# Will this change to a Trainium2 kernel pass its check?

The kernel runs 3 model parts in a row (unet, mamba780, pythia1b) on the 8 cores of one Trainium2 chip. It is written with Tile and Bass and kept as a source tree under src/, which a build step joins into one file. The check builds it, runs it in the instruction-level simulator with the race detector on, and compares the outputs with a reference. The source before the change passes.

## The change

~~~diff
--- a/src/mamba/conv.py
+++ b/src/mamba/conv.py
@@ -27,13 +27,12 @@
     pe, s = k.pe, k.sb
     pe.wait_ge(k.sem("mc.dv"), 2)
     for j in range(4):
-        for q in range(3):
-            at = LEFT - 3 + j + 128 * q
-            mm = pe.matmul(bank[32 * q : 32 * q + 32, 0:128], s["dpg"][:, j], s["uS"][:, 0, at : at + 128], start=(j == 0), stop=(j == 3), tile_position=(0, 32 * q))
+        at = LEFT - 3 + j
+        mm = pe.matmul(bank[0:32, 0:384], s["dpg"][:, j], s["uS"][:, 0, at : at + 384], start=(j == 0), stop=(j == 3), tile_position=(0, 0))
     mm.then_inc(k.sem("mc.pe"), 1)
 def share_send(k, bank):
     s, a, v, ac, dv = k.sb, k.act, k.dve, k.sem("mc.ac"), k.sem("mc.dv")
-    x, e, m = bank[0:96, 0:128], s["pga"][:], s["pgm"][:]
+    x, e, m = bank[0:32, 0:384], s["pga"][:], s["pgm"][:]
     a.wait_ge(k.sem("mc.pe"), 1)
     a.activation(e, x, ACT.Abs).then_inc(ac, 1)
     a.wait_ge(ac, 1)
@@ -48,5 +47,5 @@
     v.tensor_tensor(s["pgs"][:], x, m, ALU.mult).then_inc(dv, 1)
     k.pool.wait_ge(dv, 4)
     for b, name in enumerate(("putT", "getT")):
-        to_all(k, s[name][:], s["pgs"][b : 6 * SHARE : 2, :], "R (j c) t -> S (R c) (j t)", k.sem("mq.in"), k.sem("mg.l"), j=3)
+        to_all(k, s[name][:], s["pgs"][b : 2 * SHARE : 2, :], "R c t -> S (R c) t", k.sem("mq.in"), k.sem("mg.l"))
 
--- a/src/mamba/plan.py
+++ b/src/mamba/plan.py
@@ -19,10 +19,11 @@
 PLAN += pack("UA", 19456, [("wcol", (P, 10), BF), ("pick", (P, 112), BF)])
 PLAN += pack("UA", 2560, [("xrow", (LAST, CH), BF), ("xres", (P, 12, LAST), BF)])
 PLAN += pack("MA", 0, [("sq", (P, CHUNKS, 384), BF)])
+PLAN += pack("MA", 0, [("pga", (32, 384), F32), ("pgm", (32, 384), F32), ("pgs", (32, 384), BF)])
 PLAN += pack("MA", 0, [("sz", (P, 3, MINE), BF), ("mg", (P, 3, MINE), BF), ("gT", (P, 3, 384), BF), ("sqj", (P, MINE), BF)])
 PLAN += pack("MA", 7680, [("Rb", (P, 384), F32), ("uS", (P, 4, 392), BF), ("valT", (P, 3, 384), BF), ("putT", (P, 384), BF), ("getT", (P, 384), BF)])
 PLAN += pack("MA", 16992, [
-    ("dg", (P, 12, 128), BF), ("dpg", (P, 4, 32), BF), ("pga", (96, 128), F32), ("pgm", (96, 128), F32), ("pgs", (96, 128), BF), ("dskip", (P, 3, 128), BF),
+    ("dg", (P, 12, 128), BF), ("dpg", (P, 4, 32), BF), ("dskip", (P, 3, 128), BF),
     ("mvrow", (17, 128), BF), ("trow", (4, 512), BF), ("tpg", (4, 2 * SHARE), BF), ("brow3", (1, 18), BF), ("gcol", (P, 17), F32), ("tapc", (P, 16), F32), ("b18", (P, 18), F32), ("skc", (P, 3), F32), ("rst", (P, 3), F32),
     ("dx", (P, 18), F32), ("dl", (P, 18), F32), ("dt", (P, 18), F32), ("da", (P, 18), F32), ("na", (P, 6), F32), ("nrl", (P, 18), F32),
     ("tot", (P, 18), F32), ("er", (P, 18), F32), ("de", (P, 18), F32), ("et", (P, 18), F32), ("ssq", (P, 3), F32),
~~~

## Review

Which regions and offsets does src/mamba/plan.py give to pga, pgm, pgs, sq, sz, mg, gT and the tiles around them?

~~~text
$ cat -n src/mamba/plan.py | sed -n '1,60p'
1	from concourse import bass
2	from src.common.arena import pack
3	from src.common.kernel import BF, F32, P
4	from src.mamba.config import CH, CHUNKS, EXTRA, HEADS, INNER, LAST, MINE, ROWS, SHARE, STATE
5	from src.unet.plan import LOADS as UNET_LOADS
6	KC = CHUNKS + EXTRA
7	PLAN = pack("CONST", 4096, [("tri", (P, 128), F32), ("ones_f", (P, 128), F32), ("mask4", (P, 512), BF), ("mask_f", (P, 512), F32)])
8	PLAN += pack("MW", 0, [("wu", (P, KC, MINE), BF), ("wz", (P, KC, MINE), BF), ("wpg", (P, KC, 2 * SHARE), BF), ("wpi", (P, CHUNKS, 2 * SHARE), BF), ("wdt", (P, KC, HEADS), BF)])
9	PLAN += pack("CONST", 1632, [("tri_bf", (P, 128), BF), ("dah", (P, 18), BF), ("dal", (P, 18), BF), ("gT24", (P, 3, 32), BF)])
10	PLAN += pack("MO", 0, [("wor", (P, 3, CH), BF)])
11	PLAN += pack("UG", 0, [("rx", (ROWS, 3, CH), BF), ("r24", (96, 2, CH), BF), ("link", (P, 384), BF), ("put2", (P, 2, 128), BF), ("pb", (P, 2, CH), BF),
12	                       ("ssg24", (LAST, 8), F32), ("ssr", (96, 8, 3), F32)])
13	PLAN += pack("UG", 9216, [("yb", (P, 3, 512), BF)])
14	PLAN += pack("UG", 15360, [("p24", (96, 512), BF)])
15	PLAN += pack("MA", 7680, [("rb", (P, 3, CH), BF)])
16	PLAN += pack("UA", 6400, [
17	    ("E", (P, 18, 128), BF), ("vald", (P, 3, MINE), BF), ("vald2", (P, 2, MINE), BF), ("S1", (P, MINE), BF), ("S2", (P, MINE), BF),
18	    ("ysum", (P, 2, MINE), F32)])
19	PLAN += pack("UA", 19456, [("wcol", (P, 10), BF), ("pick", (P, 112), BF)])
20	PLAN += pack("UA", 2560, [("xrow", (LAST, CH), BF), ("xres", (P, 12, LAST), BF)])
21	PLAN += pack("MA", 0, [("sq", (P, CHUNKS, 384), BF)])
22	PLAN += pack("MA", 0, [("sz", (P, 3, MINE), BF), ("mg", (P, 3, MINE), BF), ("gT", (P, 3, 384), BF), ("sqj", (P, MINE), BF)])
23	PLAN += pack("MA", 7680, [("Rb", (P, 384), F32), ("uS", (P, 4, 392), BF), ("valT", (P, 3, 384), BF), ("putT", (P, 384), BF), ("getT", (P, 384), BF)])
24	PLAN += pack("MA", 16992, [
25	    ("dg", (P, 12, 128), BF), ("dpg", (P, 4, 32), BF), ("pga", (96, 128), F32), ("pgm", (96, 128), F32), ("pgs", (96, 128), BF), ("dskip", (P, 3, 128), BF),
26	    ("mvrow", (17, 128), BF), ("trow", (4, 512), BF), ("tpg", (4, 2 * SHARE), BF), ("brow3", (1, 18), BF), ("gcol", (P, 17), F32), ("tapc", (P, 16), F32), ("b18", (P, 18), F32), ("skc", (P, 3), F32), ("rst", (P, 3), F32),
27	    ("dx", (P, 18), F32), ("dl", (P, 18), F32), ("dt", (P, 18), F32), ("da", (P, 18), F32), ("na", (P, 6), F32), ("nrl", (P, 18), F32),
28	    ("tot", (P, 18), F32), ("er", (P, 18), F32), ("de", (P, 18), F32), ("et", (P, 18), F32), ("ssq", (P, 3), F32),
29	    ("rs", (96, 3), F32), ("rs24", (24, 1), F32), ("pickx", (P, 112), F32),
30	    ("f2", (P, 12), F32), ("f3", (P, 6), F32)])
31	PLAN += pack("UG", 12288, [("pb2", (P, CH), BF)])
32	PLAN += pack("MA", 16992, [("rxs", (96, 3, 512), BF), ("vald3", (P, MINE), BF)])
33	FIRST = UNET_LOADS
34	L_U, L_UX, L_KP, L_Z, L_ZX, L_O = range(FIRST, FIRST + 6)
35	LOADS = FIRST + 6
36	def _rows(dst, src):
37	    by = src.rearrange("(r q) n -> r q n", q=160)
38	    return [(dst[:, 0:8], src.rearrange("(r q) n -> q r n", q=160)[0:128])] + [(dst[:, 8 + h], by[:, 128 + h : 160 : 2]) for h in range(2)]
39	def _extra(dst, src):
40	    last = src[1408:1440].rearrange("(c h) n -> c h n", h=2)
41	    return [(dst[:, 10], src[1280:1408]), (dst[0:96, 11], src[1440:1536]), (dst[0:16, 12:14], last)]
42	def loads(k):
43	    mine = k.ins["mamba780_w_u"][:, bass.ds(k.rank(k.sp) * MINE, MINE)]
44	    return [[_rows(dst, src[0:1280]), _extra(dst, src)] for dst, src in ((k.sb["wu"], mine), (k.sb["wz"], k.ins["mamba780_w_z"]))]
45	def shared(k, eng, x):
46	    return [x[:, bass.ds(k.rank(eng) * SHARE + at, SHARE)] for at in (INNER, INNER + STATE)]
47	def shared_loads(k):
48	    out = []
49	    for b, src in enumerate(shared(k, k.pool, k.ins["mamba780_w_u"])):
50	        dst = k.sb["wpg"][:, :, SHARE * b : SHARE * b + SHARE]
51	        out += _rows(dst, src[0:1280]) + _extra(dst, src)
52	    return out
53	def dt_loads(k):
54	    dst, src = k.sb["wdt"], k.ins["mamba780_w_dt"]
55	    return _rows(dst, src[0:1280]) + _extra(dst, src)
56	def output_loads(k):
57	    by = k.ins["mamba780_w_o"].rearrange("(m p) n -> p m n", p=128)
58	    return [[(k.sb["wor"][:, m], by[:, m]) for m in range(3)]]
59	def vectors(k):
60	    s, ins = k.sb, {x: k.ins[f"mamba780_{x}"] for x in ("g_a", "taps", "dt_bias", "a_log", "skip", "g_o")}
~~~

The lines show the plan: pga, pgm and pgs would occupy MA from 0, where sq and sz, mg, gT also lie. Hazards: overlap with sq, shifted MA offsets after 16992, dv and ac counts, PSUM shape. Where are sq, sz, mg, gT, sqj and the pg tiles used?

~~~text
$ grep -rnE '"(sq|sz|mg|gT|sqj|pga|pgm|pgs|putT|getT)"|MINE =|SHARE =|CHUNKS =|INNER =' src
src/mamba/norm.py:7:    y, sq = k.sb["yT"], k.sb["sq"]
src/mamba/norm.py:21:            mm = pe.matmul(bank[:, i : i + 1], s["sq"][:, ch, 128 * i : 128 * i + 128], s["wcol"][:, ch : ch + 1], start=(ch == 0), stop=(ch == 9))
src/mamba/config.py:3:MINE = HEADS * HEAD
src/mamba/config.py:6:CHUNKS = 10
src/mamba/config.py:9:SHARE = STATE // 8
src/mamba/rows.py:44:        mm = pe.matmul(bank[:], s["gT"][:, m, 128 * i : 128 * i + 128], s["wor"][:, m, 512 * n : 512 * n + 512], start=(m == 0), stop=(m == 2))
src/mamba/gate.py:7:    k.act.activation(k.sb["sz"][:, c], bank[:, 0:MINE], ACT.Silu, scale=k.sb["rst"][:, c : c + 1]).then_inc(k.sem("mg.ac"), 1)
src/mamba/gate.py:18:    v.tensor_tensor(s["mg"][:, c], y, s["sz"][:, c], ALU.mult).then_inc(k.sem("mg.out"), 1)
src/mamba/gate.py:22:    a.activation(s["sqj"][:], s["mg"][:, c], ACT.Square, accum_out=s["ssq"][:, c : c + 1]).then_inc(k.sem("mg.sq"), 1)
src/mamba/gate.py:27:    turn_blocks(k, zip(columns(b, 3), columns(s["mg"][:, c], 3))).then_inc(k.sem("mg.pe"), 1)
src/mamba/gate.py:33:    v.tensor_tensor(s["gT"][:, :, 128 * c : 128 * c + 128], src, gain.to_broadcast([128, 3, 128]), ALU.mult).then_inc(k.sem("mg.t"), 1)
src/mamba/plan.py:21:PLAN += pack("MA", 0, [("sq", (P, CHUNKS, 384), BF)])
src/mamba/plan.py:22:PLAN += pack("MA", 0, [("sz", (P, 3, MINE), BF), ("mg", (P, 3, MINE), BF), ("gT", (P, 3, 384), BF), ("sqj", (P, MINE), BF)])
src/mamba/plan.py:23:PLAN += pack("MA", 7680, [("Rb", (P, 384), F32), ("uS", (P, 4, 392), BF), ("valT", (P, 3, 384), BF), ("putT", (P, 384), BF), ("getT", (P, 384), BF)])
src/mamba/plan.py:25:    ("dg", (P, 12, 128), BF), ("dpg", (P, 4, 32), BF), ("pga", (96, 128), F32), ("pgm", (96, 128), F32), ("pgs", (96, 128), BF), ("dskip", (P, 3, 128), BF),
src/mamba/conv.py:36:    x, e, m = bank[0:96, 0:128], s["pga"][:], s["pgm"][:]
src/mamba/conv.py:48:    v.tensor_tensor(s["pgs"][:], x, m, ALU.mult).then_inc(dv, 1)
src/mamba/conv.py:50:    for b, name in enumerate(("putT", "getT")):
src/mamba/conv.py:51:        to_all(k, s[name][:], s["pgs"][b : 6 * SHARE : 2, :], "R (j c) t -> S (R c) (j t)", k.sem("mq.in"), k.sem("mg.l"), j=3)
src/mamba/ssd.py:15:        mm = pe.matmul(bank[:, t], s["putT"][:, t], s["getT"][:, t])
src/mamba/ssd.py:36:        mm = pe.transpose(b5[:, 512 + 128 * c : 640 + 128 * c], s["putT"][:, 128 * c : 128 * c + 128], eye[:])
src/mamba/ssd.py:77:    k.pe.matmul(bank[:, 0:MINE], k.sb["getT"][:, 128 * c : 128 * c + 128], k.sb[f"S{c}"][:]).then_inc(k.sem("ms.pe"), 1)
src/pythia/config.py:2:CHUNKS = CH // 128
src/unet/config.py:2:MINE = CH // 8
src/unet/config.py:3:CHUNKS = 10
~~~

The grep placed sq in src/mamba/norm.py. What do its lines show of the writes and reads of sq, and of the semaphores they raise?

~~~text
$ cat -n src/mamba/norm.py | sed -n '1,60p'
1	from src.common.exchange import arrival
2	from src.common.kernel import ACT, ALU
3	from src.mamba.config import CH, CHUNKS, EPS
4	GATHER = 4
5	SPLIT = (("mn.sqd", range(0, 7)), ("mn.sqa", range(7, 10)))
6	def squares(k):
7	    y, sq = k.sb["yT"], k.sb["sq"]
8	    for eng in (k.dve, k.act):
9	        for piece, value in (("A", 48), ("F", 96), ("B", 48)):
10	            eng.wait_ge(arrival(k, GATHER, piece), value)
11	    for ch in SPLIT[0][1]:
12	        k.dve.tensor_tensor(sq[:, ch], y[:, ch], y[:, ch], ALU.mult).then_inc(k.sem("mn.sqd"), 1)
13	    for ch in SPLIT[1][1]:
14	        k.act.activation(sq[:, ch], y[:, ch], ACT.Square).then_inc(k.sem("mn.sqa"), 1)
15	def sums(k, bank):
16	    s, pe, v, tp, dv = k.sb, k.pe, k.dve, k.sem("mn.pe"), k.sem("mn.dv")
17	    for name, chunks in SPLIT:
18	        pe.wait_ge(k.sem(name), len(chunks))
19	    for i in range(3):
20	        for ch in range(CHUNKS):
21	            mm = pe.matmul(bank[:, i : i + 1], s["sq"][:, ch, 128 * i : 128 * i + 128], s["wcol"][:, ch : ch + 1], start=(ch == 0), stop=(ch == 9))
22	    mm.then_inc(tp, 1)
23	    v.wait_ge(tp, 1)
24	    v.tensor_scalar(s["rst"][:], bank[:, 0:3], 1.0 / CH, EPS, ALU.mult, ALU.add).then_inc(dv, 1)
25	    a, ac, rst = k.act, k.sem("mn.ac"), s["rst"][:]
26	    a.wait_ge(dv, 1)
27	    a.activation(rst, rst, ACT.Ln).then_inc(ac, 1)
28	    a.wait_ge(ac, 1)
29	    a.activation(rst, rst, ACT.Exp, scale=-0.5).then_inc(ac, 1)
30	def spread(k, bank):
31	    s, pe, tp = k.sb, k.pe, k.sem("mn.pe")
32	    pe.wait_ge(k.sem("mn.ac"), 2)
33	    for i in range(3):
34	        mm = pe.matmul(bank[:, 128 * i : 128 * i + 128], s["rst"][:, i : i + 1].to_broadcast([128, 128]), s["eye"][:])
35	    mm.then_inc(tp, 1)
36	    k.dve.wait_ge(tp, 2)
37	    k.dve.tensor_copy(s["Rb"][:], bank[:, 0:384]).then_inc(k.sem("mn.dv"), 1)
~~~

The change moves arithmetic in share and share_send of src/mamba/conv.py. Where are these functions, and those of gate and norm, called, and in which file is their order set?

~~~text
$ grep -rnE 'share_send|conv\.|gate\.|norm\.|mc\.(dv|ac|pe)|def to_all|def pack' src
src/mamba/conv.py:9:    k.dve.memset(k.sb["uS"][:, :, 0:LEFT], 0.0).then_inc(k.sem("mc.dv"), 1)
src/mamba/conv.py:14:    v.tensor_tensor(k.sb["uS"][:, x, LEFT : LEFT + 384], k.ps[BANK[x]][:, 0:384], k.sb["Rb"][:], ALU.mult).then_inc(k.sem("mc.dv"), 1)
src/mamba/conv.py:17:    pe.wait_ge(k.sem("mc.dv"), 4 + x)
src/mamba/conv.py:21:    mm.then_inc(k.sem("mc.pe"), 1)
src/mamba/conv.py:24:    a.wait_ge(k.sem("mc.pe"), 1 + x)
src/mamba/conv.py:25:    a.activation(s["valT"][:, x - 1], k.ps[BANK[x]][:, 0:384], ACT.Silu).then_inc(k.sem("mc.ac"), 1)
src/mamba/conv.py:28:    pe.wait_ge(k.sem("mc.dv"), 2)
src/mamba/conv.py:33:    mm.then_inc(k.sem("mc.pe"), 1)
src/mamba/conv.py:34:def share_send(k, bank):
src/mamba/conv.py:35:    s, a, v, ac, dv = k.sb, k.act, k.dve, k.sem("mc.ac"), k.sem("mc.dv")
src/mamba/conv.py:37:    a.wait_ge(k.sem("mc.pe"), 1)
src/mamba/ssd.py:27:    pe.wait_ge(k.sem("mc.ac"), 7)
src/schedule.py:25:    conv.block1(k)
src/schedule.py:30:    conv.convolve1(k)
src/schedule.py:33:    conv.block2(k)
src/schedule.py:39:    conv.convolve2(k)
src/schedule.py:42:    conv.block3(k)
src/schedule.py:53:    conv.send(k, 3, "gB")
src/schedule.py:69:    norm.squares(k)
src/schedule.py:74:        norm.sums(k, b[7])
src/schedule.py:77:    norm.spread(k, b[6])
src/schedule.py:78:    m_conv.pad(k)
src/schedule.py:79:    m_conv.scale(k, 0)
src/schedule.py:82:    m_conv.share(k, b[2])
src/schedule.py:83:    m_conv.share_send(k, b[2])
src/schedule.py:88:        m_conv.scale(k, x)
src/schedule.py:95:    m_conv.scale(k, 3)
src/schedule.py:101:        m_conv.taps(k, x)
src/schedule.py:102:        m_conv.activate(k, x)
src/schedule.py:108:    gate.silu(k, 2, b[6])
src/schedule.py:119:    gate.gate(k, 2, b[1])
src/schedule.py:122:    gate.turn(k, 2, b[6])
src/schedule.py:129:    gate.silu(k, 1, b[3])
src/schedule.py:131:    gate.gate(k, 1, b[5])
src/schedule.py:134:    gate.silu(k, 0, b[6])
src/schedule.py:135:    gate.turn(k, 1, b[3])
src/schedule.py:136:    gate.gate(k, 0, b[4])
src/schedule.py:141:    gate.turn(k, 0, b[6])
src/schedule.py:159:    p_norm.mean(k, b[6][:, 312:336])
src/schedule.py:163:    p_norm.variance(k, b[6][:, 336:360])
(44 lines in all)
~~~

The grep named src/schedule.py: norm.squares at 69, share at 82, share_send at 83 and gate.silu from 108. Which engine order lies between sq and the pg tiles?

~~~text
$ cat -n src/schedule.py | sed -n '55,134p'
55	    p_prep.keys(k, range(0, 3), (k.ps[4], k.ps[5]), k.ps[7])
56	    prep.gains(k)
57	    warm(k, 3, k.ps[7])
58	    output.project(k)
59	    prep.late_gains(k)
60	    p_prep.columns(k, k.ps[6])
61	    p_prep.keys(k, range(3, 6), (k.ps[0], k.ps[1]), k.ps[7])
62	def mamba_stream(k, y0):
63	    after_gather(k, 4, k.sp)
64	    stream.issue(k, pythia.L_VP, pythia.values(k) + pythia.up(k, 0) + pythia.up(k, 1))
65	    output.own_rows(k, y0)
66	def mamba_layer(k, y0):
67	    b = k.ps
68	    k.pe.wait_ge(k.sem("pk.ac"), 6)
69	    norm.squares(k)
70	    output.turn_rows(k, b[5])
71	    def aside(k):
72	        proj.dt(k, b[0])
73	        proj.group(k, b[1])
74	        norm.sums(k, b[7])
75	    proj.first(k, b[3], aside)
76	    decay.steps(k, b[0])
77	    norm.spread(k, b[6])
78	    m_conv.pad(k)
79	    m_conv.scale(k, 0)
80	    proj.channels(k, b[4], 128)
81	    decay.cumulate(k, b[0])
82	    m_conv.share(k, b[2])
83	    m_conv.share_send(k, b[2])
84	    decay.fades(k, 0, b[7], "mn.dv", 1)
85	    decay.fades(k, 1, b[0], "md.dv", 8)
86	    decay.fades(k, 2, b[6], "mn.dv", 2)
87	    for x in (1, 2):
88	        m_conv.scale(k, x)
89	    decay.fades(k, 3, b[7], "mf.ac", 4)
90	    decay.fades(k, 4, b[0], "mf.ac", 8)
91	    decay.factors(k)
92	    load_table(k, SILU)
93	    k.pe.wait_ge(k.sem("un.y"), 4)
94	    proj.channels(k, b[5], 256)
95	    m_conv.scale(k, 3)
96	    rows.residual(k)
97	    output.send_rows(k, y0)
98	    stream.issue_by(k.pool, k.sem("w.qkv"), pythia.attention(k, "kv"))
99	    rows.repeat(k)
100	    for x in (1, 2, 3):
101	        m_conv.taps(k, x)
102	        m_conv.activate(k, x)
103	    k.pe.wait_ge(k.sem("mf.ac"), 16)
104	    ssd.link(k, b[7])
105	    ssd.turn(k)
106	    ssd.values(k)
107	    proj.gate(k, b[6], 2, "mf.ac", 12)
108	    gate.silu(k, 2, b[6])
109	    ssd.late_values(k, 1)
110	    ssd.state(k, 2, b[0])
111	    ssd.state_copy(k, 2, b[0])
112	    ssd.inside(k, 2, b[1])
113	    ssd.late_values(k, 0)
114	    ssd.carried_pe(k, 2, b[2])
115	    ssd.carried_dve(k, 2, b[2])
116	    ssd.state(k, 1, b[3])
117	    ssd.inside(k, 1, b[5])
118	    ssd.inside(k, 0, b[4])
119	    gate.gate(k, 2, b[1])
120	    ssd.state_copy(k, 1, b[3])
121	    rows.spread(k, 0, b[2], (k.sem("ms.dv"), 11))
122	    gate.turn(k, 2, b[6])
123	    m_output.partial24(k, b[7])
124	    ssd.carried_pe(k, 1, b[0])
125	    k.pe.wait_ge(k.sem("mg.dv"), 1)
126	    k.pe.wait_ge(k.sem("mr.rx"), 1)
127	    m_output.residual_rows(k, b[1], b[2])
128	    proj.gate(k, b[3], 1, "ms.dv", 12)
129	    gate.silu(k, 1, b[3])
130	    ssd.carried_dve(k, 1, b[0])
131	    gate.gate(k, 1, b[5])
132	    m_output.residual_turn(k, b[2])
133	    proj.gate(k, b[6], 0, "mg.t", 2)
134	    gate.silu(k, 0, b[6])
~~~

Order shown: sums, share, share_send, then gate.silu at 108. Removing three pg tiles moves dskip down, while the pack of rxs and vald3 at plan.py line 32 stays at 16992. How does src/common/arena.py round sizes and check offsets?

~~~text
$ cat -n src/common/arena.py | sed -n '1,60p'
1	from contextlib import contextmanager
2	from src.common.kernel import BF, F32, P
3	BASE, END = 16640, 229344
4	SIZES = dict(CONST=8192, UW=33280, UG=23040, UA=19968, MO=9216, PK=49152, MA=27648, MW=29696, YT=7680, SPARE=4832)
5	START, _at = {}, BASE
6	for _name, _size in SIZES.items():
7	    START[_name] = _at
8	    _at += _size
9	assert _at <= END and not any(x % 256 for x in START.values()), START
10	def pack(region, byte, tensors):
11	    rows = []
12	    for name, shape, dtype in tensors:
13	        size = 2 if dtype == BF else 4
14	        for n in shape[1:]:
15	            size *= n
16	        rows.append((name, shape, dtype, region, byte))
17	        byte += (size + 31) // 32 * 32
18	    assert byte <= SIZES[region], (region, name, byte)
19	    return rows
20	def place(k, plan):
21	    for name, shape, dtype, region, byte in plan:
22	        k.sb[name] = k.nc.alloc_sbuf_tensor_at(name, list(shape), dtype, offset=START[region] + byte)
23	def banks(k):
24	    for i in range(8):
25	        k.ps[i] = k.nc.alloc_psum_tensor(f"bank{i}", [P, 512], F32)
26	@contextmanager
27	def section(k, name, ready=(), engines=("pe", "act", "dve", "pool", "sp")):
28	    k.sb.touched, k.ps.touched, done = frozenset(), frozenset(), {}
29	    with k.tc.tile_critical(name=name, done=done):
30	        yield
31	        tiles = [t[:] for t in (*(k.sb[n] for n in sorted(k.sb.touched)), *(k.ps[i] for i in sorted(k.ps.touched)))]
32	        for e in engines:
33	            fin = k.sem(f"{name}.{e}")
34	            getattr(k, e).nop().then_inc(fin, 1)
35	            done[(fin, 1)] = tiles
36	        for sem, tensors in ready:
37	            done[(k.sem(sem), 1)] = [t[:] for t in tensors]
~~~

The grep placed readers of putT and getT in src/mamba/ssd.py. Which lines there write vald3 and read dskip, and with which waits?

~~~text
$ cat -n src/mamba/ssd.py | sed -n '1,80p'
1	from src.common.kernel import ALU, BF
2	from src.mamba.config import HEAD, HEADS, MINE
3	INSIDE, CARRIED_PE, CARRIED_DV = {2: 5, 1: 8, 0: 9}, {2: 6, 1: 10}, {2: 11, 1: 13}
4	FIRST_DV = {2: 6, 1: 8, 0: 10}
5	STATE_DV, STATE_PE, COPIED_DV = {2: 5, 1: 7}, {2: 4, 1: 7}, {2: 9, 1: 12}
6	def heads(ap):
7	    return ap.rearrange("p (h e) -> p h e", h=HEADS)
8	def over(col, c, n):
9	    return col[:, HEADS * c : HEADS * c + HEADS].unsqueeze(2).to_broadcast([128, HEADS, n])
10	def link(k, bank):
11	    s, pe, a, v = k.sb, k.pe, k.act, k.dve
12	    pe.wait_ge(k.sem("mq.in"), 32)
13	    for c in range(3):
14	        t = slice(128 * c, 128 * c + 128)
15	        mm = pe.matmul(bank[:, t], s["putT"][:, t], s["getT"][:, t])
16	    mm.then_inc(k.sem("ms.pe"), 1)
17	    a.wait_ge(k.sem("ms.pe"), 1)
18	    a.copy(s["link"][:], bank[:, 0:384]).then_inc(k.sem("ms.ac"), 1)
19	    v.wait_ge(k.sem("ms.ac"), 1)
20	    v.wait_ge(k.sem("mf.ac"), 18)
21	    for c in (2, 1, 0):
22	        e = s["E"][:, 6 * c : 6 * c + 6]
23	        v.tensor_tensor(e, e, s["link"][:, 128 * c : 128 * c + 128].unsqueeze(1).to_broadcast([128, HEADS, 128]), ALU.mult).then_inc(k.sem("ms.dv"), 1)
24	def turn(k):
25	    s, pe, sp = k.sb, k.pe, k.sem("ms.pe")
26	    b4, b5, eye = k.ps[4][:].bitcast(BF), k.ps[5][:].bitcast(BF), s["eye_bf"]
27	    pe.wait_ge(k.sem("mc.ac"), 7)
28	    pe.wait_ge(k.sem("mq.in"), 32)
29	    for c in range(3):
30	        for m in range(3):
31	            dst = (b4[:, 512 * c : 512 * c + 384] if c < 2 else b5[:, 0:384])[:, 128 * m : 128 * m + 128]
32	            mm = pe.transpose(dst, s["valT"][:, m, 128 * c : 128 * c + 128], eye[:])
33	        if c == 1:
34	            mm.then_inc(sp, 1)
35	    for c in range(2):
36	        mm = pe.transpose(b5[:, 512 + 128 * c : 640 + 128 * c], s["putT"][:, 128 * c : 128 * c + 128], eye[:])
37	    mm.then_inc(sp, 1)
38	def turned(k, c):
39	    b4, b5 = k.ps[4][:].bitcast(BF), k.ps[5][:].bitcast(BF)
40	    return heads(b4[:, 512 * c : 512 * c + 384] if c < 2 else b5[:, 0:384])
41	def values(k):
42	    s, v, a, sp, dv = k.sb, k.dve, k.act, k.sem("ms.pe"), k.sem("ms.dv")
43	    a.wait_ge(sp, 3)
44	    a.copy(s["put2"][:].rearrange("p c n -> p (c n)"), k.ps[5][:].bitcast(BF)[:, 512:768]).then_inc(k.sem("ms.ac"), 1)
45	    v.wait_ge(sp, 2)
46	    v.tensor_tensor(heads(s["vald3"][:]), turned(k, 0), over(s["f3"], 0, HEAD), ALU.mult).then_inc(dv, 1)
47	    v.tensor_tensor(heads(s["vald2"][:, 1]), turned(k, 1), over(s["f2"], 1, HEAD), ALU.mult).then_inc(dv, 1)
48	    v.wait_ge(k.sem("ms.ac"), 2)
49	    v.tensor_tensor(heads(s["vald"][:, 2]), turned(k, 2), over(s["dt"], 2, HEAD), ALU.mult).then_inc(dv, 1)
50	def late_values(k, c):
51	    s, v, dv = k.sb, k.dve, k.sem("ms.dv")
52	    if c == 1:
53	        v.tensor_tensor(heads(s["vald2"][:, 0]), turned(k, 0), over(s["f2"], 0, HEAD), ALU.mult).then_inc(dv, 1)
54	    v.tensor_tensor(heads(s["vald"][:, c]), turned(k, c), over(s["dt"], c, HEAD), ALU.mult).then_inc(dv, 1)
55	def state(k, n, bank):
56	    s, pe = k.sb, k.pe
57	    pe.wait_ge(k.sem("ms.dv"), STATE_DV[n])
58	    pe.wait_ge(k.sem("ms.ac"), 2)
59	    terms = ((0, s["vald3"][:]), (1, s["vald2"][:, 1])) if n == 2 else ((0, s["vald2"][:, 0]),)
60	    for c, val in terms:
61	        mm = pe.matmul(bank[:, 0:MINE], s["put2"][:, c], val, start=(c == 0), stop=(c == n - 1))
62	    mm.then_inc(k.sem("ms.pe"), 1)
63	def state_copy(k, n, bank):
64	    k.dve.wait_ge(k.sem("ms.pe"), STATE_PE[n])
65	    k.dve.tensor_copy(k.sb[f"S{n}"][:], bank[:, 0:MINE]).then_inc(k.sem("ms.dv"), 1)
66	def inside(k, c, bank):
67	    s, pe = k.sb, k.pe
68	    pe.wait_ge(k.sem("ms.dv"), FIRST_DV[c])
69	    for m in range(3):
70	        pe.matmul(bank[:, 128 * m : 128 * m + 128], s["valT"][:, m, 128 * c : 128 * c + 128], s["dskip"][:, m], start=(m == 0), stop=False, skip_group_check=True)
71	    for h in range(HEADS):
72	        mm = pe.matmul(bank[:, HEAD * h : HEAD * h + HEAD], s["E"][:, 6 * c + h], s["vald"][:, c, HEAD * h : HEAD * h + HEAD],
73	                       start=False, stop=(h == HEADS - 1), skip_group_check=True)
74	    mm.then_inc(k.sem("ms.pe"), 1)
75	def carried_pe(k, c, bank):
76	    k.pe.wait_ge(k.sem("ms.dv"), COPIED_DV[c])
77	    k.pe.matmul(bank[:, 0:MINE], k.sb["getT"][:, 128 * c : 128 * c + 128], k.sb[f"S{c}"][:]).then_inc(k.sem("ms.pe"), 1)
78	def carried_dve(k, c, bank):
79	    k.dve.wait_ge(k.sem("ms.pe"), CARRIED_PE[c])
80	    k.dve.tensor_tensor(heads(k.sb["ysum"][:, c - 1]), heads(bank[:, 0:MINE]), over(k.sb["er"], c, HEAD), ALU.mult).then_inc(k.sem("ms.dv"), 1)
~~~

Beyond ssd.py, the tiles around the moved offset matter. Which lines in src name dskip, vald3, vald2, rxs, dpg, mvrow, trow, tpg or dg?

~~~text
$ grep -rnE '"(dskip|vald|vald2|vald3|rxs|dpg|dg|mvrow|trow|tpg|brow3|skc)"|vald|VALD' src
src/mamba/rows.py:22:    k.act.copy(s["rxs"][:, i], bank[0:96, :]).then_inc(k.sem("mr.rx"), 1)
src/mamba/rows.py:67:    v.scalar_tensor_tensor(s["yb"][0:96, i], bank[0:96, :], s["rs"][:, i : i + 1], s["rxs"][:, i], ALU.mult, ALU.add).then_inc(k.sem("mr.y"), 1)
src/mamba/plan.py:17:    ("E", (P, 18, 128), BF), ("vald", (P, 3, MINE), BF), ("vald2", (P, 2, MINE), BF), ("S1", (P, MINE), BF), ("S2", (P, MINE), BF),
src/mamba/plan.py:25:    ("dg", (P, 12, 128), BF), ("dpg", (P, 4, 32), BF), ("pga", (96, 128), F32), ("pgm", (96, 128), F32), ("pgs", (96, 128), BF), ("dskip", (P, 3, 128), BF),
src/mamba/plan.py:26:    ("mvrow", (17, 128), BF), ("trow", (4, 512), BF), ("tpg", (4, 2 * SHARE), BF), ("brow3", (1, 18), BF), ("gcol", (P, 17), F32), ("tapc", (P, 16), F32), ("b18", (P, 18), F32), ("skc", (P, 3), F32), ("rst", (P, 3), F32),
src/mamba/plan.py:32:PLAN += pack("MA", 16992, [("rxs", (96, 3, 512), BF), ("vald3", (P, MINE), BF)])
src/mamba/plan.py:61:    g, r = ins["g_a"], s["mvrow"]
src/mamba/plan.py:69:    out += [(s["trow"][:, 0:384], mine, False)] + [(s["tpg"][:, SHARE * b : SHARE * b + SHARE], x, False) for b, x in enumerate(shared(k, k.act, ins["taps"]))]
src/mamba/plan.py:70:    return out + [(s["brow3"][:, 6 * i : 6 * i + 6], ins[x].unsqueeze(0), False) for i, x in enumerate(("dt_bias", "a_log", "skip"))]
src/mamba/conv.py:20:        mm = pe.matmul(k.ps[BANK[x]][:, 0:384], s["dg"][:, 4 * (x - 1) + j], s["uS"][:, x, at : at + 384], start=(j == 0), stop=(j == 3))
src/mamba/conv.py:32:            mm = pe.matmul(bank[32 * q : 32 * q + 32, 0:128], s["dpg"][:, j], s["uS"][:, 0, at : at + 128], start=(j == 0), stop=(j == 3), tile_position=(0, 32 * q))
src/mamba/ssd.py:46:    v.tensor_tensor(heads(s["vald3"][:]), turned(k, 0), over(s["f3"], 0, HEAD), ALU.mult).then_inc(dv, 1)
src/mamba/ssd.py:47:    v.tensor_tensor(heads(s["vald2"][:, 1]), turned(k, 1), over(s["f2"], 1, HEAD), ALU.mult).then_inc(dv, 1)
src/mamba/ssd.py:49:    v.tensor_tensor(heads(s["vald"][:, 2]), turned(k, 2), over(s["dt"], 2, HEAD), ALU.mult).then_inc(dv, 1)
src/mamba/ssd.py:53:        v.tensor_tensor(heads(s["vald2"][:, 0]), turned(k, 0), over(s["f2"], 0, HEAD), ALU.mult).then_inc(dv, 1)
src/mamba/ssd.py:54:    v.tensor_tensor(heads(s["vald"][:, c]), turned(k, c), over(s["dt"], c, HEAD), ALU.mult).then_inc(dv, 1)
src/mamba/ssd.py:59:    terms = ((0, s["vald3"][:]), (1, s["vald2"][:, 1])) if n == 2 else ((0, s["vald2"][:, 0]),)
src/mamba/ssd.py:70:        pe.matmul(bank[:, 128 * m : 128 * m + 128], s["valT"][:, m, 128 * c : 128 * c + 128], s["dskip"][:, m], start=(m == 0), stop=False, skip_group_check=True)
src/mamba/ssd.py:72:        mm = pe.matmul(bank[:, HEAD * h : HEAD * h + HEAD], s["E"][:, 6 * c + h], s["vald"][:, c, HEAD * h : HEAD * h + HEAD],
src/mamba/prep.py:10:    k.dve.memset(k.sb["mvrow"][:], 0.0).then_inc(k.sem("mp.dv"), 1)
src/mamba/prep.py:30:    four = s["tpg"][:].rearrange("j (b c) -> j c b", b=2).unsqueeze(1).to_broadcast([4, 4, 16, 2])
src/mamba/prep.py:31:    v.tensor_copy(s["trow"][:, 384:512].rearrange("j (g c b) -> j g c b", g=4, b=2), four).then_inc(k.sem("mp.t"), 1)
src/mamba/prep.py:34:    turn(k, [(b[:, 0:17], s["mvrow"][:]), *zip(turned(b[:, 32:48], 4, 4), turned(s["trow"][:], 4))])
src/mamba/prep.py:35:    pe.matmul(bank[:, 64:82], s["ones_bf"][0:1, :], s["brow3"][:]).then_inc(tp, 1)
src/mamba/prep.py:44:    v.tensor_copy(s["skc"][0:64, :], s["b18"][0:64, 12:18:2])
src/mamba/prep.py:45:    v.tensor_copy(s["skc"][64:128, :], s["b18"][64:128, 13:18:2]).then_inc(dv, 1)
src/mamba/prep.py:56:        out, ones = (s["dg"][:, i], s["eye_bf"][:]) if i < 12 else (s["dpg"][:, i - 12], s["pick"][:, 80:112])
src/mamba/prep.py:59:        mm = v.tensor_scalar(s["dskip"][:, m], s["eye_bf"][:], s["skc"][:, m : m + 1], None, ALU.mult)
~~~

The dskip writer was printed at src/mamba/prep.py line 59. Which engine writes dskip and dpg there, and what waits stand before the writes?

~~~text
$ cat -n src/mamba/prep.py | sed -n '1,66p'
1	from src.common.consts import pick_table, second_table
2	from src.common.kernel import ACT, ALU, BF
3	from src.common.stream import loaded
4	from src.common.turn import columns as turned, turn
5	from src.mamba.config import FOLD, MASK
6	from src.mamba.plan import L_U, L_UX, L_Z, L_ZX, vectors
7	NVEC = 14
8	def columns_begin(k):
9	    k.dve.memset(k.sb["prow"][:], 0.0)
10	    k.dve.memset(k.sb["mvrow"][:], 0.0).then_inc(k.sem("mp.dv"), 1)
11	def dmas(k):
12	    ld = k.sem("mp.ld")
13	    table = k.nc.inline_tensor(second_table(), name="second_table")
14	    pick = k.nc.inline_tensor(pick_table(), name="pick_table")
15	    k.act.wait_ge(k.sem("mp.dv"), 1)
16	    for dst, src, slow in vectors(k):
17	        k.act.dma_start(out=dst, in_=src, allow_slow_non_contiguous=slow).then_inc(ld, 16)
18	    k.act.dma_start(out=k.sb["tri"][:], in_=table[:, :]).then_inc(ld, 16)
19	    k.act.dma_start(out=k.sb["pickx"][:], in_=pick[:, :]).then_inc(ld, 16)
20	def masks(k):
21	    k.pool.memset(k.sb["ones_f"][:], 1.0)
22	    m = k.sb["mask_f"][:].rearrange("p (i t) -> p i t", i=4)
23	    k.pool.memset(m, 0.0).then_inc(k.sem("mp.pool"), 1)
24	    k.pool.wait_ge(k.sem("mp.pool"), 1)
25	    k.pool.affine_select(m, m, pattern=[[0, 4], [1, 128]], compare_op=ALU.is_ge, fill=MASK, base=0, channel_multiplier=-1).then_inc(k.sem("mp.pool"), 1)
26	def columns(k, bank):
27	    s, pe, v, tp, dv = k.sb, k.pe, k.dve, k.sem("mp.pe"), k.sem("mp.dv")
28	    b = bank[:].bitcast(BF)
29	    v.wait_ge(k.sem("mp.ld"), 16 * (NVEC + 2))
30	    four = s["tpg"][:].rearrange("j (b c) -> j c b", b=2).unsqueeze(1).to_broadcast([4, 4, 16, 2])
31	    v.tensor_copy(s["trow"][:, 384:512].rearrange("j (g c b) -> j g c b", g=4, b=2), four).then_inc(k.sem("mp.t"), 1)
32	    pe.wait_ge(k.sem("mp.ld"), 16 * (NVEC + 2))
33	    pe.wait_ge(k.sem("mp.t"), 1)
34	    turn(k, [(b[:, 0:17], s["mvrow"][:]), *zip(turned(b[:, 32:48], 4, 4), turned(s["trow"][:], 4))])
35	    pe.matmul(bank[:, 64:82], s["ones_bf"][0:1, :], s["brow3"][:]).then_inc(tp, 1)
36	    v.memset(s["wcol"][:], 1.0)
37	    v.wait_ge(tp, 1)
38	    v.wait_ge(k.sem("mp.pool"), 2)
39	    v.tensor_copy(s["mask4"][:], s["mask_f"][:]).then_inc(dv, 1)
40	    v.tensor_copy(s["gcol"][:], b[:, 0:17]).then_inc(dv, 1)
41	    v.tensor_copy(s["tapc"][:], b[:, 32:48]).then_inc(dv, 1)
42	    v.tensor_copy(s["b18"][:], bank[:, 64:82]).then_inc(dv, 1)
43	    v.wait_ge(dv, 5)
44	    v.tensor_copy(s["skc"][0:64, :], s["b18"][0:64, 12:18:2])
45	    v.tensor_copy(s["skc"][64:128, :], s["b18"][64:128, 13:18:2]).then_inc(dv, 1)
46	    v.wait_ge(dv, 6)
47	    v.memset(s["wcol"][:, 0:1], 2.0)
48	    v.memset(s["wcol"][0:96, 1:2], 2.0)
49	    v.memset(s["wcol"][0:16, 8:10], 2.0)
50	    v.tensor_copy(s["tri_bf"][:], s["tri"][:])
51	    v.tensor_copy(s["pick"][:], s["pickx"][:]).then_inc(dv, 1)
52	def diagonals(k):
53	    s, v = k.sb, k.dve
54	    v.wait_ge(k.sem("mp.dv"), 7)
55	    for i in range(16):
56	        out, ones = (s["dg"][:, i], s["eye_bf"][:]) if i < 12 else (s["dpg"][:, i - 12], s["pick"][:, 80:112])
57	        v.tensor_scalar(out, ones, s["tapc"][:, i : i + 1], None, ALU.mult)
58	    for m in range(3):
59	        mm = v.tensor_scalar(s["dskip"][:, m], s["eye_bf"][:], s["skc"][:, m : m + 1], None, ALU.mult)
60	    mm.then_inc(k.sem("mp.dv"), 1)
61	def scaled(k, eng, name, chunks):
62	    w, done = k.sb[name], k.sem("mp.w" if eng is k.dve else "mp.wa")
63	    for ch in chunks:
64	        col = k.sb["gcol"][:, ch : ch + 1]
65	        if eng is k.dve:
66	            eng.tensor_scalar(w[:, ch], w[:, ch], col, None, ALU.mult).then_inc(done, 1)
~~~

ssd.py showed vald3 written at 46 and dskip read by PE at 70, with new dskip likely from 20320 under vald3 at 20064. prep.py 59 shows DVE writing dskip. Which lines of lib/concourse name a tracker for reads of memory that another tensor wrote last?

~~~text
$ grep -rnE 'class .*(Read|Stale|Uninit|Overwr|Alias).*(Exception|Error|Race|Condition|\))|(reads|read) .{0,60}(other|another|different) (tensor|allocation|tile)|never written' lib/concourse
(library or docs, not printed)
~~~

The last grep pointed to lib/concourse/bass_interp_rust.pyi line 462, a read check on unwritten or another tensor's bytes that is likely on. What do the lines around it say of when it raises?

~~~text
$ cat -n lib/concourse/bass_interp_rust.pyi | sed -n '445,485p'
(library or docs, not printed)
~~~

The mamba order past gate.turn was printed from src/schedule.py. Where are prep's diagonals called, before the vald3 writes?

~~~text
$ cat -n src/schedule.py | sed -n '10,60p'
10	from src.unet.config import TAPS
11	def after_sends(k, n, *engs):
12	    for eng in engs:
13	        eng.wait_ge(*sent(k, n))
14	def after_gather(k, n, *engs):
15	    for eng in engs:
16	        eng.wait_ge(arrival(k, n, "B"), 16 * (n // 2 + 1))
17	def unet_layer(k):
18	    load.dmas(k)
19	    stream.issue(k, unet.L_C1, unet.taps(k, 1, TAPS[:2]))
20	    q, key = unet.query_key(k, "q"), unet.query_key(k, "k")
21	    load.turn(k)
22	    prep.columns_begin(k)
23	    rows.squares_begin(k)
24	    prep.masks(k)
25	    conv.block1(k)
26	    load.late_dmas(k)
27	    after_gather(k, 0, k.act)
28	    prep.dmas(k)
29	    warm(k, 27, k.ps[7])
30	    conv.convolve1(k)
31	    after_gather(k, 0, k.sp)
32	    stream.issue(k, unet.L_C2, unet.taps(k, 2, TAPS) + q[:1])
33	    conv.block2(k)
34	    after_sends(k, 1, k.sp, k.act)
35	    stream.issue(k, unet.L_K, key[:1] + q[1:] + key[1:])
36	    stream.issue_by(k.act, k.sem("w.v"), unet.value(k))
37	    stream.issue_by(k.act, k.sem("w.o"), unet.out(k))
38	    warm(k, 25, k.ps[0])
39	    conv.convolve2(k)
40	    after_sends(k, 1, k.pool)
41	    stream.issue_by(k.pool, k.sem("w.qkv"), pythia.attention(k, "q"))
42	    conv.block3(k)
43	    after_gather(k, 2, k.sp)
44	    first, later = mamba.loads(k)
45	    stream.issue(k, mamba.L_U, first + pythia.early(k) + later + mamba.output_loads(k))
46	    after_gather(k, 2, k.pool)
47	    stream.issue_by(k.pool, k.sem("w.dt"), mamba.dt_loads(k))
48	    stream.issue_by(k.pool, k.sem("w.dt"), mamba.shared_loads(k))
49	    prep.columns(k, k.ps[7])
50	    prep.diagonals(k)
51	    warm(k, 24, k.ps[5])
52	    attention.run(k, p_prep.dmas)
53	    conv.send(k, 3, "gB")
54	    k.pe.wait_ge(k.sem("un.h"), 8)
55	    p_prep.keys(k, range(0, 3), (k.ps[4], k.ps[5]), k.ps[7])
56	    prep.gains(k)
57	    warm(k, 3, k.ps[7])
58	    output.project(k)
59	    prep.late_gains(k)
60	    p_prep.columns(k, k.ps[6])
~~~

The stub says that by default a read whose bytes were last written through another tensor raises. schedule.py puts prep.diagonals at 50, values at 106, inside at 112. The dskip hazard likely fires. Does the run stop at the dskip read?

## Verdict

1. The change moves pga, pgm and pgs to MA 0, 1536 and 3072, and removes them from the pack at MA 16992.
2. That pack holds dg (3072 bytes) and dpg (256), so dskip starts at 16992 + 3072 + 256 = 20320. Before, pga (512), pgm (512) and pgs (256) stood between, and dskip started at 21600.
3. plan.py line 32 keeps rxs at 16992 (3072 bytes) and vald3 at 20064 to 20832 (768 bytes). Before, vald3 covered dpg and pga. Now it covers dpg and the first 512 bytes of dskip, which are m=0 and m=1.
4. DVE writes dskip in prep.diagonals (schedule.py 50) and vald3 in ssd.values (106, ssd.py 46). PE in inside(2) waits for ms.dv 6, three link and three values increments, then reads dskip at ssd.py 70. The order is fixed, so this is no race: the bytes are vald3's.
5. pga over sq: PE reads sq in sums before share, and ACT waits for mc.pe 1. That hazard is closed.
6. Counts of mc.dv, mc.ac and mc.pe are unchanged; 384 F32 columns fit the 512 of a bank.
7. The dskip read weighs most: bad read.

Forecast: bad read.

## The check

~~~text
tile_stack_unet_mamba780_pythia1b.py: 39 modules, 1946 lines
E   concourse.bass_interp.WorkerFailure: Worker process crashed during simulation: 1 (exit code 1), 2 (exit code 1), 5 (exit code 1), 6 (exit code 1)
E   Worker 1 raised RuntimeError: Attempt to read data for sbuf tensor timed_kernel/dskip_194 (id: 106) accessed memory that's potentially conflicting with
E     - timed_kernel/vald3_222 (debug: Some(OpDebugInfo(OpDebugInfoData { op_name: None, tensorizer_id: None, filename: Some("tile_stack_unet_mamba780_pythia1b.py"), lineno: Some(159), bass_funcname: Some("common_arena__place"), kernel_name: Some("test_tile_stack_unet_mamba780_pythia1b:timed_kernel"), 
E    [len(self.mem_ids) = 176]
E   caused by RuntimeError: in instruction I-2353: OpDebugInfo(OpDebugInfoData { op_name: None, tensorizer_id: None, filename: Some("tile_stack_unet_mamba780_pythia1b.py"), lineno: Some(387), bass_funcname: Some("mamba_ssd__inside"), kernel_name: Some("test_tile_stack_unet_mamba780_pythia1b:timed_kernel"), 
E   (The other workers' errors are in this exception's `raised`, and on stderr.)
1 failed
~~~

## Finding the cause

The check stopped worker 1 on a read of dskip that conflicts with vald3, in mamba_ssd inside. The unwaited source read of pgs under mg is open. What do the docs say of a remote send's source while local_sem has not been waited for?

~~~text
$ grep -rnE '(source|src|in_|sender|send'"'"'s).{0,120}(local_sem|still read|reads? (of|its)|overwrit|reus)|local_sem' docs/trainium-docs
(library or docs, not printed)
~~~

bass.py 811 defines the broadcast. What does its text say the local semaphore orders, and what may a writer of the source do before it?

~~~text
$ cat -n lib/concourse/bass.py | sed -n '735,812p'
(library or docs, not printed)
~~~

One cure puts bytes that are dead by ssd.values under vald3. trow is a candidate to stand between dpg and dskip. Which lines of src name trow, tpg or pgs in any form?

~~~text
$ grep -rnE 'trow|tpg|pgs' src
src/mamba/plan.py:22:PLAN += pack("MA", 0, [("pga", (32, 384), F32), ("pgm", (32, 384), F32), ("pgs", (32, 384), BF)])
src/mamba/plan.py:27:    ("mvrow", (17, 128), BF), ("trow", (4, 512), BF), ("tpg", (4, 2 * SHARE), BF), ("brow3", (1, 18), BF), ("gcol", (P, 17), F32), ("tapc", (P, 16), F32), ("b18", (P, 18), F32), ("skc", (P, 3), F32), ("rst", (P, 3), F32),
src/mamba/plan.py:70:    out += [(s["trow"][:, 0:384], mine, False)] + [(s["tpg"][:, SHARE * b : SHARE * b + SHARE], x, False) for b, x in enumerate(shared(k, k.act, ins["taps"]))]
src/mamba/conv.py:47:    v.tensor_tensor(s["pgs"][:], x, m, ALU.mult).then_inc(dv, 1)
src/mamba/conv.py:50:        to_all(k, s[name][:], s["pgs"][b : 2 * SHARE : 2, :], "R c t -> S (R c) t", k.sem("mq.in"), k.sem("mg.l"))
src/mamba/prep.py:30:    four = s["tpg"][:].rearrange("j (b c) -> j c b", b=2).unsqueeze(1).to_broadcast([4, 4, 16, 2])
src/mamba/prep.py:31:    v.tensor_copy(s["trow"][:, 384:512].rearrange("j (g c b) -> j g c b", g=4, b=2), four).then_inc(k.sem("mp.t"), 1)
src/mamba/prep.py:34:    turn(k, [(b[:, 0:17], s["mvrow"][:]), *zip(turned(b[:, 32:48], 4, 4), turned(s["trow"][:], 4))])
~~~

No line named a path that orders the mg write behind the source read of pgs, so that hazard stays open. prep.py 31 writes a part of trow and 34 reads trow, both before vald3. Does the check pass once trow stands between dpg and dskip?

The message names a read of dskip in mamba_ssd inside that meets bytes of vald3. In plan.py the change took pga, pgm and pgs (512 + 512 + 256 bytes) out of the pack at MA 16992, so dskip slid from 21600 to 16992 + 3072 + 256 = 20320. The separate pack of rxs and vald3 kept its place, with vald3 from 20064 to 20832, so it covers the first 512 bytes of dskip. DVE writes dskip in prep.diagonals, then vald3 in ssd.values; PE waits for ms.dv 6, by when vald3 is written, and reads dskip at ssd.py line 70. trow (1024 bytes) is used by prep.columns and no later; PE's read of it ends before DVE passes its wait on mp.pe there, so vald3 may cover it.

~~~diff
--- a/src/mamba/plan.py
+++ b/src/mamba/plan.py
@@ -23,8 +23,8 @@
 PLAN += pack("MA", 0, [("sz", (P, 3, MINE), BF), ("mg", (P, 3, MINE), BF), ("gT", (P, 3, 384), BF), ("sqj", (P, MINE), BF)])
 PLAN += pack("MA", 7680, [("Rb", (P, 384), F32), ("uS", (P, 4, 392), BF), ("valT", (P, 3, 384), BF), ("putT", (P, 384), BF), ("getT", (P, 384), BF)])
 PLAN += pack("MA", 16992, [
-    ("dg", (P, 12, 128), BF), ("dpg", (P, 4, 32), BF), ("dskip", (P, 3, 128), BF),
-    ("mvrow", (17, 128), BF), ("trow", (4, 512), BF), ("tpg", (4, 2 * SHARE), BF), ("brow3", (1, 18), BF), ("gcol", (P, 17), F32), ("tapc", (P, 16), F32), ("b18", (P, 18), F32), ("skc", (P, 3), F32), ("rst", (P, 3), F32),
+    ("dg", (P, 12, 128), BF), ("dpg", (P, 4, 32), BF), ("trow", (4, 512), BF), ("dskip", (P, 3, 128), BF),
+    ("mvrow", (17, 128), BF), ("tpg", (4, 2 * SHARE), BF), ("brow3", (1, 18), BF), ("gcol", (P, 17), F32), ("tapc", (P, 16), F32), ("b18", (P, 18), F32), ("skc", (P, 3), F32), ("rst", (P, 3), F32),
     ("dx", (P, 18), F32), ("dl", (P, 18), F32), ("dt", (P, 18), F32), ("da", (P, 18), F32), ("na", (P, 6), F32), ("nrl", (P, 18), F32),
     ("tot", (P, 18), F32), ("er", (P, 18), F32), ("de", (P, 18), F32), ("et", (P, 18), F32), ("ssq", (P, 3), F32),
     ("rs", (96, 3), F32), ("rs24", (24, 1), F32), ("pickx", (P, 112), F32),
~~~

The dskip read should no longer fail, since dskip now starts at 21344, past the end of vald3 at 20832. The run should get to gate(1). There the DVE write of mg may be reported as a race with the send that reads pgs; if the detector finds an order, the kernel likely passes.

~~~text
tile_stack_unet_mamba780_pythia1b.py: 39 modules, 1946 lines
E   concourse.bass_interp.WorkerRaceCondition: Worker process crashed during simulation: 1 (exit code 1), 2 (exit code 1), 3 (exit code 1), 4 (exit code 1), 5 (exit code 1), 6 (exit code 1), 7 (exit code 1), 8 (exit code 1)
E   Worker 1 raised bass_rust.RaceCondition: Single-core race (core 0)
E   WRITE(timed_kernel/mg_184) without proper synchronization with prior op READ(timed_kernel/pgs_182) that updates mg_l to 16, but this WRITE only waited on mg_l >= 0. The prior op reads the source of core 0's remote-DMA group 20: 8 of 8 directions arrived; core 0 semaphore 176: arrival value 2, this WRITE is ordered after 32; core 4 semaphore 176: arrival value 26, this WRITE is ordered after 0; core 6 semaphore 176: arrival value 26, this WRITE is ordered after 0; core 3 semaphore 176: arrival value 26, this WRITE is ordered after 0; core 2 semaphore 176: arrival value 26, this WRITE is ordered after 0; core 7 semaphore 176: arrival value 30, this WRITE is ordered after 0; core 1 semaphore 176: arrival value 26, this WRITE is ordered after 0; core 5 semaphore 176: arrival value 26, this WRITE is ordered after 0 (semaphore values counted in increments since the start of the program).
E   Prior Instruction I-1915 :  PL RemoteDMABroadcastHostgenTriggerAnt wait:S[unet_pe]>=1 out=[dt.bfloat16@timed_kernel/putT_190_set:[[384, 128], [1, 384]]] in=[dt.bfloat16@timed_kernel/pgs_182_set:[[768, 16], [1, 384]]] contiguous_bytes=768 remote_sem=176 remote_sem_name=mq_in local_sem_update=SyncUpdate(sync_type='semaphore', id=177, ant_name='mg_l', update_mode='sem-add-imm', update_value=16, update_reg=None) src_stride_d=0 src_stride_i=524288 src_stride_j=0 dst_stride_s=4194304 dst_stride_i=262144 dst_stride_j=0 dim_i=16 dim_j=1 dst_shared=False cce=0 cce_dtype=0 replica_group_size=8 port_peer_only=False  layer=timed_kernel
E   Current Instruction I-2474 : DVE TensorTensor wait:S[mg_dv]>=2 out=[dt.bfloat16@timed_kernel/mg_184_set+384:[[1152, 128], [1, 384]]] in=[dt.float32@timed_kernel/ysum_174_set:[[768, 128], [1, 384]], dt.bfloat16@timed_kernel/sz_183_set+384:[[1152, 128], [1, 384]]] op=AluOpType.mult  update:S[mg_out]++1 layer=timed_kernel
E   Prior READ AP: PhysicalAccessPattern(ap=[[768, 16], [1, 384]], offset=0, dtype=dt.bfloat16, dynamic_ap_info=None, memref='timed_kernel/pgs_182', memsetref='timed_kernel/pgs_182_set', shape_register=None, bass_ap=None)
E   Current WRITE AP: PhysicalAccessPattern(ap=[[1152, 128], [1, 384]], offset=384, dtype=dt.bfloat16, dynamic_ap_info=None, memref='timed_kernel/mg_184', memsetref='timed_kernel/mg_184_set', shape_register=None, bass_ap=None)
E   Shadow view of prior READ:1500
E   Shadow view of current WRITE:1386
E   Prior Instruction Traceback:
E     File "test_sim_stack_unet_mamba780_pythia1b.py", line 1161, in test_tile_stack_unet_mamba780_pythia1b
E       _rtest()
E     File "test_sim_stack_unet_mamba780_pythia1b.py", line 867, in test_tile_stack_unet_mamba780_pythia1b
E       _ret = tile_stack_unet_mamba780_pythia1b_kernel(tc, ins, outs)
E     File "src/main.py:9, in tile_stack_unet_mamba780_pythia1b_kernel
E       schedule__run(common_kernel__Kernel(tc, ins, outs))
E     File "src/schedule.py:226, in schedule__run
E       schedule__mamba_layer(k, y0)
E     File "src/schedule.py:83, in schedule__mamba_layer
E       mamba_conv__share_send(k, b[2])
E     File "src/mamba/conv.py:50, in mamba_conv__share_send
E       common_exchange__to_all(k, s[name][:], s["pgs"][b : 2 * mamba_config__SHARE : 2, :], "R c t -> S (R c) t", k.sem("mq.in"), k.sem("mg.l"))
E     File "src/common/exchange.py:5, in common_exchange__to_all
E       return k.pool.remote_dma_broadcast_einops(dst, src, remote_sem=arrived, local_sem=local, repeat=pattern, sizes=sizes or None)
E     File "concourse/bass.py", line 830, in remote_dma_broadcast_einops
E   Current Instruction Traceback:
E     File "test_sim_stack_unet_mamba780_pythia1b.py", line 1161, in test_tile_stack_unet_mamba780_pythia1b
E       _rtest()
E     File "test_sim_stack_unet_mamba780_pythia1b.py", line 867, in test_tile_stack_unet_mamba780_pythia1b
E       _ret = tile_stack_unet_mamba780_pythia1b_kernel(tc, ins, outs)
E     File "src/main.py:9, in tile_stack_unet_mamba780_pythia1b_kernel
E       schedule__run(common_kernel__Kernel(tc, ins, outs))
E     File "src/schedule.py:226, in schedule__run
E       schedule__mamba_layer(k, y0)
E     File "src/schedule.py:131, in schedule__mamba_layer
E       mamba_gate__gate(k, 1, b[5])
E     File "src/mamba/gate.py:18, in mamba_gate__gate
E       v.tensor_tensor(s["mg"][:, c], y, s["sz"][:, c], common_kernel__ALU.mult).then_inc(k.sem("mg.out"), 1)
E   caused by RuntimeError: in instruction I-2474: OpDebugInfo(OpDebugInfoData { op_name: None, tensorizer_id: None, filename: Some("tile_stack_unet_mamba780_pythia1b.py"), lineno: Some(416), bass_funcname: Some("mamba_gate__gate"), kernel_name: Some("test_tile_stack_unet_mamba780_pythia1b:timed_kernel"), 
E   (The other workers' errors are in this exception's `raised`, and on stderr.)
1 failed
~~~

dskip was cured, and the open hazard fired: the write of mg at c=1 is not ordered after the source read of pgs. Does the check pass when pgs has bytes of its own in the pack at MA 16992, behind dskip?

The message names a WRITE of mg (gate.py line 18, from schedule.py 131) not ordered after a READ of pgs by the send at conv.py 50, which raises mg.l to 16; the write waited for mg.l at 0. The change put pgs at MA 0 + 1536 + 1536 = 3072 to 3840, and mg[:, 1] lies at 2304 + 768 = 3072 to 3840, the same bytes. The wait for mq.in at 32 covers arrivals on this core and says nothing of the reads for the seven others; the wait for mg.l stands much later. Before the change, pgs lay in the pack at MA 16992, apart from mg. pga and pgm have engine readers and writers, ordered by mc.ac and mc.dv, so they can stay at MA 0.

~~~diff
--- a/src/mamba/plan.py
+++ b/src/mamba/plan.py
@@ -19,11 +19,11 @@
 PLAN += pack("UA", 19456, [("wcol", (P, 10), BF), ("pick", (P, 112), BF)])
 PLAN += pack("UA", 2560, [("xrow", (LAST, CH), BF), ("xres", (P, 12, LAST), BF)])
 PLAN += pack("MA", 0, [("sq", (P, CHUNKS, 384), BF)])
-PLAN += pack("MA", 0, [("pga", (32, 384), F32), ("pgm", (32, 384), F32), ("pgs", (32, 384), BF)])
+PLAN += pack("MA", 0, [("pga", (32, 384), F32), ("pgm", (32, 384), F32)])
 PLAN += pack("MA", 0, [("sz", (P, 3, MINE), BF), ("mg", (P, 3, MINE), BF), ("gT", (P, 3, 384), BF), ("sqj", (P, MINE), BF)])
 PLAN += pack("MA", 7680, [("Rb", (P, 384), F32), ("uS", (P, 4, 392), BF), ("valT", (P, 3, 384), BF), ("putT", (P, 384), BF), ("getT", (P, 384), BF)])
 PLAN += pack("MA", 16992, [
-    ("dg", (P, 12, 128), BF), ("dpg", (P, 4, 32), BF), ("trow", (4, 512), BF), ("dskip", (P, 3, 128), BF),
+    ("dg", (P, 12, 128), BF), ("dpg", (P, 4, 32), BF), ("trow", (4, 512), BF), ("dskip", (P, 3, 128), BF), ("pgs", (32, 384), BF),
     ("mvrow", (17, 128), BF), ("tpg", (4, 2 * SHARE), BF), ("brow3", (1, 18), BF), ("gcol", (P, 17), F32), ("tapc", (P, 16), F32), ("b18", (P, 18), F32), ("skc", (P, 3), F32), ("rst", (P, 3), F32),
     ("dx", (P, 18), F32), ("dl", (P, 18), F32), ("dt", (P, 18), F32), ("da", (P, 18), F32), ("na", (P, 6), F32), ("nrl", (P, 18), F32),
     ("tot", (P, 18), F32), ("er", (P, 18), F32), ("de", (P, 18), F32), ("et", (P, 18), F32), ("ssq", (P, 3), F32),
~~~

The race between mg and pgs should be gone, since pgs now lies at 22112 to 22880, behind dskip and clear of mg, rxs and vald3. The pack stays shorter than before the change by 512 bytes. The check likely passes.

~~~text
tile_stack_unet_mamba780_pythia1b.py: 39 modules, 1946 lines
Relative error of output 0 in the simulator: 2.766e-03
Relative error of output 1 in the simulator: 4.561e-03
Relative error of output 2 in the simulator: 5.539e-03
1 passed
~~~

The fix was run again with one part left out at a time (lines of the changed kernel):
- src/mamba/plan.py:22: not needed, the check passes without it.
- src/mamba/plan.py:26: needed, the last part left.

What is left of the fix, which passes:

~~~diff
--- a/src/mamba/plan.py
+++ b/src/mamba/plan.py
@@ -23,8 +23,8 @@
 PLAN += pack("MA", 0, [("sz", (P, 3, MINE), BF), ("mg", (P, 3, MINE), BF), ("gT", (P, 3, 384), BF), ("sqj", (P, MINE), BF)])
 PLAN += pack("MA", 7680, [("Rb", (P, 384), F32), ("uS", (P, 4, 392), BF), ("valT", (P, 3, 384), BF), ("putT", (P, 384), BF), ("getT", (P, 384), BF)])
 PLAN += pack("MA", 16992, [
-    ("dg", (P, 12, 128), BF), ("dpg", (P, 4, 32), BF), ("dskip", (P, 3, 128), BF),
-    ("mvrow", (17, 128), BF), ("trow", (4, 512), BF), ("tpg", (4, 2 * SHARE), BF), ("brow3", (1, 18), BF), ("gcol", (P, 17), F32), ("tapc", (P, 16), F32), ("b18", (P, 18), F32), ("skc", (P, 3), F32), ("rst", (P, 3), F32),
+    ("dg", (P, 12, 128), BF), ("dpg", (P, 4, 32), BF), ("trow", (4, 512), BF), ("dskip", (P, 3, 128), BF), ("pgs", (32, 384), BF),
+    ("mvrow", (17, 128), BF), ("tpg", (4, 2 * SHARE), BF), ("brow3", (1, 18), BF), ("gcol", (P, 17), F32), ("tapc", (P, 16), F32), ("b18", (P, 18), F32), ("skc", (P, 3), F32), ("rst", (P, 3), F32),
     ("dx", (P, 18), F32), ("dl", (P, 18), F32), ("dt", (P, 18), F32), ("da", (P, 18), F32), ("na", (P, 6), F32), ("nrl", (P, 18), F32),
     ("tot", (P, 18), F32), ("er", (P, 18), F32), ("de", (P, 18), F32), ("et", (P, 18), F32), ("ssq", (P, 3), F32),
     ("rs", (96, 3), F32), ("rs24", (24, 1), F32), ("pickx", (P, 112), F32),
~~~

## Why

In src/mamba/plan.py the change took pga, pgm and pgs out of the pack at MA 16992, so dskip slid from 21600 to 20320, under vald3 at 20064 to 20832. DVE wrote vald3 in ssd.values before PE read dskip in ssd.inside, and the first run stopped at that read. With trow in between, dskip started at 21344 and that error was gone.

That first try left pgs at MA 3072 to 3840, the bytes of mg[:, 1]. The DVE write of mg was not ordered after the send's read of pgs, and the run raised a RaceCondition. Moving pgs behind dskip as well passed.

In the versions that passed, vald3 covered only dpg and pga, or dpg and trow, and the pgs that the send read lay apart from mg; each version that failed broke one or both.

Read before the verdict: src/mamba/plan.py:1-60, src/mamba/norm.py:1-60, src/schedule.py:55-134, src/common/arena.py:1-60, src/mamba/ssd.py:1-80, src/mamba/prep.py:1-66, lib/concourse/bass_interp_rust.pyi:445-485, src/schedule.py:10-60.
